# Will this change to a Trainium2 kernel pass its check?

The kernel runs 3 model parts in a row (pythia1b, helium, granmoe) on the 8 cores of one Trainium2 chip. It is written with Tile and Bass and kept as a source tree under src/, which a build step joins into one file. The check builds it, runs it in the instruction-level simulator with the race detector on, and compares the outputs with a reference. The source before the change passes.

## The change

~~~diff
--- a/src/common/exchange.py
+++ b/src/common/exchange.py
@@ -53,9 +53,9 @@
     return Mark(k.ports[name].arrived, k.ports[name].total, None)
 def sent(k, name):
     return Mark(k.ports[name].sent, k.ports[name].own, None)
-def signal(k, name, *after):
+def signal(k, name, buffers, *after):
     port = _open(k, name, after)
-    inst = k.pool.remote_sem_update_broadcast(port.arrived, port.sent)
+    inst = k.pool.remote_sem_update_broadcast(port.arrived, port.sent, release=[k.a[buffer] for buffer in buffers.split()])
     port.total = inst.ins.remote_sem_inc()
 def scatter(k, name, send, recv, *after):
     _send(k, name, recv, send, after, rearrange="R p S t -> S p R t")
--- a/src/granmoe/body.py
+++ b/src/granmoe/body.py
@@ -7,7 +7,7 @@
 from src.helium import finish as h_finish
 def decode(k):
     k.act.preload_act_table_set("natural_log_exp_and_others")
-    lane_1 = h_body.down_lane(k, 1, ("dve", "act", "act", "act", "dve", "act", "dve", "act"))
+    lane_1 = h_body.down_lane(k, 1, ("act",))
     lane_0 = h_finish.fold_on_dve(k, 0)
     squared = project.inputs(k, 6)
     take(lane_1, 2)
--- a/src/granmoe/prepare.py
+++ b/src/granmoe/prepare.py
@@ -46,6 +46,7 @@
         k.hold(on, *k.stream.marks("v_stage"))
         by_lane = k.a["v_past"][:, lane].rearrange("p (b e) -> p b e", b=SEQS)
         k.values_made += (k.done(engine, copy(by_lane[:, seqs], source[:, lane, seqs])),)
+        yield
 def _turned(k, w, outs):
     by_cos, by_sin = (k.a["f_tmp"][:, n, :].rearrange("p (d h e) -> p d h e", d=TILES, h=2) for n in range(2))
     k.hold(k.dve, k.now("dve"))
@@ -72,8 +73,8 @@
     k.hold(k.dve, k.loaded["g_wv"])
     yield from _gained(k, k.a["g_wv"], (k.a["f_v"], k.a["f_v"]))
 def cross_output(k):
-    k.hold(k.dve, k.loaded["g_wo"])
     for q in range(4):
         here, there = slice(32 * q, 32 * q + 32), slice(32 * (q ^ 2), 32 * (q ^ 2) + 32)
         k.output_crossed = k.done("dve", k.dve.tensor_copy(k.a["g_wo"][here, 1, :], k.a["g_wo"][there, 0, :]))
+        yield
 
--- a/src/granmoe/project.py
+++ b/src/granmoe/project.py
@@ -9,9 +9,10 @@
     k.pool.memset(k.a["g_x"], 0.0)
     k.cleared = k.settle("pool", k.pool.memset(k.a["g_mix"], 0.0))
 def keep_residual(k):
+    k.hold(k.pool, arrival(k, "y"))
     for j in range(2):
-        k.hold(k.pool, arrival(k, f"y{j}"))
-        k.kept[j] = k.done("pool", k.pool.tensor_copy(k.a["y_last"][:, j], k.a[f"recv_y{j}"][:, 0:4, HALF - SEQS :]))
+        last = k.a["recv_y"][:, 0:4, (j + 1) * HALF - SEQS : (j + 1) * HALF]
+        k.kept = k.done("pool", k.pool.tensor_copy(k.a["y_last"][:, j], last))
 def inputs(k, bank):
     k.bank(bank)
     out = k.a.f32(bank, P, TILES * SEQS)
--- a/src/helium/body.py
+++ b/src/helium/body.py
@@ -1,5 +1,7 @@
 from src.common import exchange
 from src.common.exchange import arrival, sent
+from src.common.kit import take
+from src.granmoe import prepare
 from src.helium import down, gate_up, norm
 from src.helium.config import HID_TILES
 ROOT_BANK = 1
@@ -12,11 +14,13 @@
         if f == 1:
             norm.root(k, ROOT_BANK)
             k.act.preload_act_table_set("silu_and_others")
-            exchange.signal(k, "read", k.root_summed)
+            exchange.signal(k, "read", "recv_x", k.root_summed)
+    crossed = prepare.cross_output(k)
     for f in range(HID_TILES):
         filled = gate_up.product(k, f, 1)
         gate_up.scale(k, f, filled)
         gate_up.join(k, f)
+        take(crossed, f // 2 % 2)
     k.gate_up_done = k.now("pe")
 def decoded_parts(k):
     k.hold(k.act, sent(k, "part_a"))
--- a/src/helium/gate_up.py
+++ b/src/helium/gate_up.py
@@ -1,6 +1,7 @@
 from src.common.kit import ACT, ALU
 from src.common.shapes import HALF
 from src.helium.config import tile_rows
+from src.helium.norm import of_tile
 BANKS = (0, 2, 3, 4, 5, 6, 7)
 def _weights(k, name, i, lane, f):
     if name == "w_gate":
@@ -19,7 +20,7 @@
             w, loaded = _weights(k, ("w_gate", "h_up")[which], i, lane, f)
             k.hold(k.pe, loaded)
             first, last = lane == i == 0, lane == 1 and i == 7
-            inst = k.pe.matmul(out, w, k.a[f"recv_y{lane}"][:, i, :], start=first and which == 0, stop=last, skip_group_check=True)
+            inst = k.pe.matmul(out, w, of_tile(k, i, lane), start=first and which == 0, stop=last, skip_group_check=True)
     return k.done("pe", inst)
 def scale(k, f, filled):
     rows = tile_rows(f)
--- a/src/helium/norm.py
+++ b/src/helium/norm.py
@@ -5,21 +5,25 @@
 from src.common.shapes import CORES, HALF, P
 from src.helium.config import WIDTH
 from src.pythia1b.plan import GAIN_H
-def scale_input(k, lane):
-    k.hold(k.dve, k.squared[lane], k.kept[lane])
+def squares(k, n):
+    k.hold(k.act, arrival(k, "y"))
+    half = k.a["recv_y"][:, 4 * n : 4 * n + 4].rearrange("p i f -> p (i f)")
+    k.squared = k.done("act", k.act.activation(k.a[f"h_sq{n}"].rearrange("p r t -> p (r t)"), half, ACT.Square))
+def scale_input(k):
+    k.hold(k.dve, k.squared, k.kept)
     for i in range(CORES):
-        y, gain = k.a[f"recv_y{lane}"][:, i, :], k.a["gains"][:, GAIN_H + 2 * i + lane : GAIN_H + 2 * i + lane + 1]
-        k.scaled[lane] = k.done("dve", k.dve.tensor_scalar(y, y, gain, None, ALU.mult))
-def squares(k, lane):
-    k.hold(k.act, arrival(k, f"y{lane}"))
-    k.squared[lane] = k.done("act", k.act.activation(k.a[f"h_sq{lane}"], k.a[f"recv_y{lane}"], ACT.Square))
+        for j in range(2):
+            gain = k.a["gains"][:, GAIN_H + 2 * i + j : GAIN_H + 2 * i + j + 1]
+            k.scaled = k.done("dve", k.dve.tensor_scalar(of_tile(k, i, j), of_tile(k, i, j), gain, None, ALU.mult))
+def of_tile(k, i, lane):
+    return k.a["recv_y"][:, i, lane * HALF : (lane + 1) * HALF]
 def add_squares(k):
-    lane_0, lane_1 = k.a["h_sq0"], k.a["h_sq1"]
-    exact = lane_1.rearrange("p r t -> p (r t)").bitcast(F32).rearrange("p (r t) -> p r t", r=4)
-    k.hold(k.dve, *k.squared)
-    k.settle("dve", k.dve.tensor_tensor(lane_0, lane_0, lane_1, ALU.add))
-    k.settle("dve", k.dve.tensor_tensor(exact, lane_0[:, 0:4], lane_0[:, 4:8], ALU.add))
-    k.square_sums = k.done("dve", k.dve.tensor_tensor(lane_0[:, 0:2], exact[:, 0:2], exact[:, 2:4], ALU.add))
+    half_0, half_1 = k.a["h_sq0"], k.a["h_sq1"]
+    exact = half_1.rearrange("p r t -> p (r t)").bitcast(F32).rearrange("p (r t) -> p r t", r=4)
+    k.hold(k.dve, k.squared)
+    k.settle("dve", k.dve.tensor_tensor(half_0, half_0, half_1, ALU.add))
+    k.settle("dve", k.dve.tensor_tensor(exact, half_0[:, 0:4], half_0[:, 4:8], ALU.add))
+    k.square_sums = k.done("dve", k.dve.tensor_tensor(half_0[:, 0:2], exact[:, 0:2], exact[:, 2:4], ALU.add))
 def root(k, bank):
     k.bank(bank)
     k.hold(k.pe, k.square_sums)
--- a/src/pythia1b/finish.py
+++ b/src/pythia1b/finish.py
@@ -17,16 +17,12 @@
                     out = k.a[to][there, :, at + P * m : at + P * m + QUAD]
                     k.residual_turned = k.done("dve", k.dve.transpose(out, rows[:, m]))
         yield
-def _add(k, half, lane, parts):
-    bias, x = k.a["bias"][:, B_OUT + lane : B_OUT + lane + 1], k.a[f"x_{half}"][:, lane, :]
+def fold(k, half):
+    k.hold(k.dve, arrival(k, f"part_{half}"))
+    take(sum_parts(k, k.a["recv_p"]))
     k.hold(k.dve, k.residual_turned, k.now("dve"))
-    return k.done("dve", k.dve.scalar_tensor_tensor(k.a[f"own_{half}"][:, lane, :], x, bias, parts, ALU.add, ALU.add))
-def fold_b(k, lane):
-    k.hold(k.dve, arrival(k, f"part_b{lane}"))
-    take(sum_parts(k, k.a[f"recv_p{lane}"]))
-    return _add(k, "b", lane, k.a["fold_tmp"][:, 0, :HALF])
-def fold_a(k):
-    k.hold(k.dve, arrival(k, "part_a"))
-    take(sum_parts(k, k.a["recv_pa"]))
-    return [_add(k, "a", j, k.a["fold_tmp"][:, 0, j * HALF : (j + 1) * HALF]) for j in range(2)][-1]
+    for j in range(2):
+        bias, x, parts = k.a["bias"][:, B_OUT + j : B_OUT + j + 1], k.a[f"x_{half}"][:, j, :], k.a["fold_tmp"][:, 0, j * HALF : (j + 1) * HALF]
+        own = k.dve.scalar_tensor_tensor(k.a[f"own_{half}"][:, j, :], x, bias, parts, ALU.add, ALU.add)
+    return k.done("dve", own)
 
--- a/src/pythia1b/plan.py
+++ b/src/pythia1b/plan.py
@@ -26,11 +26,8 @@
     ("x_b", "act", 16896, (P, 2, HALF), BF16, "down_b", "up"),
     ("x_a", "act", 17664, (P, 2, HALF), BF16, "down_b", "decode"),
     ("send_p", "act", 21504, (P, TILES, HALF), BF16, "down_b", "gate_up"),
-    ("recv_p0", "act", 27648, (P, 8, HALF), BF16, "front", "down_a"),
-    ("recv_p1", "act", 30720, (P, 8, HALF), BF16, "front", "down_a"),
-    ("recv_pa", "act", 27648, (P, 8, 2 * HALF), BF16, "gate_up", "decode"),
-    ("recv_y0", "act", 6144, (P, 8, HALF), BF16, "down_b", "gate_up"),
-    ("recv_y1", "act", 9216, (P, 8, HALF), BF16, "down_b", "gate_up"),
+    ("recv_p", "act", 27648, (P, 8, 2 * HALF), BF16, "front", "decode"),
+    ("recv_y", "act", 6144, (P, 8, 2 * HALF), BF16, "down_b", "gate_up"),
     ("own_b", "const", 4096, (P, 2, HALF), BF16, "down_b", "decode"),
     ("own_a", "const", 4864, (P, 2, HALF), BF16, "hdown", "decode"),
     ("fold_tmp", "act", 12288, (P, 2, 2 * HALF), F32, "down_b", "decode"),
--- a/src/pythia1b/second.py
+++ b/src/pythia1b/second.py
@@ -1,5 +1,5 @@
 from src.common import exchange
-from src.common.exchange import arrival, both_lanes, lane_of, row_transfer, sent
+from src.common.exchange import arrival, both_lanes, row_transfer, sent
 from src.common.fold import to_rows
 from src.common.kit import take
 from src.common.shapes import HALF
@@ -17,18 +17,14 @@
     take(prepare.fold_weights(k))
     k.weights_folded = k.now("dve")
 def down(k, half, tiles):
+    if half == "a":
+        k.hold(k.act, sent(k, "part_b"))
     for n, d in enumerate(tiles):
-        if not half:
-            k.hold(k.act, sent(k, f"part_b{d % 2}"))
-        mlp.down_tiles(k, [d], half, slice(0, HALF), 4 + n % 4, k.a["send_p"][:, d : d + 1, :])
+        mlp.down_tiles(k, [d], "ab".index(half), slice(0, HALF), 4 + n % 4, k.a["send_p"][:, d : d + 1, :])
         yield
     k.parts_kept, k.down_done = k.now("act"), k.now("pe")
-def down_half_b(k):
-    for lane in range(2):
-        take(down(k, 1, range(lane, 16, 2)))
-        exchange.scatter(k, f"part_b{lane}", lane_of(k.a["send_p"], lane), k.a[f"recv_p{lane}"], k.parts_kept)
-def send_half_a(k):
-    exchange.scatter(k, "part_a", both_lanes(k.a["send_p"]), k.a["recv_pa"], k.parts_kept, arrival(k, "y1"))
+def send_parts(k, half, *after):
+    exchange.scatter(k, f"part_{half}", both_lanes(k.a["send_p"]), k.a["recv_p"], k.parts_kept, *after)
 def turn_keys(k):
     transposed = [prepare.transpose_keys(k, group, bank) for group, bank in enumerate(KEY_BANKS)]
     k.hold(k.dve, k.weights_folded)
@@ -36,10 +32,9 @@
     for group, bank in enumerate(KEY_BANKS):
         prepare.keep_keys(k, group, bank, transposed[group], ("dve", "act")[group % 2])
     k.keys_made = (k.now("dve"), k.now("act"))
-def gather_half_b(k, lane):
-    folded = finish.fold_b(k, lane)
-    exchange.gather(k, f"y{lane}", k.a["own_b"][:, lane, :], k.a[f"recv_y{lane}"], folded, arrival(k, f"part_b{lane}"), k.keys_read)
-    return folded
+def gather_half_b(k):
+    k.folded_b = finish.fold(k, "b")
+    exchange.gather(k, "y", k.a["own_b"].rearrange("p j t -> p (j t)"), k.a["recv_y"], k.folded_b, arrival(k, "part_b"), k.keys_read)
 def turn_rows(k, half, *ready):
     halves = [(slice(96 * n, 96 * n + 96), k.a["piece"][:, n, :]) for n in range(2)]
     return to_rows(k, k.a[f"own_{half}"], halves, ROWS_BANK, ("act", "act"), *ready)
--- a/src/schedule.py
+++ b/src/schedule.py
@@ -41,23 +41,21 @@
         exchange.all_sent(k)
     store.decoded(k)
 def finish_first(k, section):
-    section.finish("recv_y0", k.scaled[0])
+    section.finish("recv_y", k.scaled)
     section.finish_loads("w_gate")
-    finish_banks(k, section, 0)
-    section.finish("recv_y1", k.scaled[1])
-    finish_banks(k, section, *range(1, 8))
+    finish_banks(k, section, *range(8))
     section.finish("h_sq0", k.square_sums)
     section.finish_loads("h_up_lo h_up_hi h_down v_stage g_wo")
     section.finish("x w_v w_q w_k h_a h_m w_up", k.up_done)
     section.finish("w_o w_down hid_a hid_b mix_t", k.down_done)
     section.finish("send_p", k.parts_kept)
-    section.finish("recv_p0 recv_p1 fold_tmp own_b", k.folded_b)
+    section.finish("recv_p fold_tmp own_b", k.folded_b)
     section.finish("x_own x_a x_b", k.residual_turned)
     section.finish("piece rows_b", k.pieces_b[-1])
     section.finish("k_past", k.keys_read)
     section.finish("keys_t", k.keys_repeated)
     section.finish("f_q f_k f_v", k.weights_folded)
-    section.finish("y_last", k.kept[1])
+    section.finish("y_last", k.kept)
     section.finish("g_x g_mix", k.cleared)
     section.finish("rows_2", k.small["biases"].now())
     section.finish_others(k.up_done)
@@ -65,7 +63,8 @@
     section.finish("h_hid h_root h_tmp0 h_tmp1", k.joined[-1])
     section.finish("h_down recv_x", k.now("pe"))
     finish_banks(k, section, 2, 3, 4, 0)
-    section.finish("w_gate h_up_lo h_up_hi recv_y0 recv_y1", k.gate_up_done)
+    section.finish("w_gate h_up_lo h_up_hi recv_y", k.gate_up_done)
+    section.finish("g_wo", k.output_crossed)
     section.finish("h_sq0", k.root_summed)
     section.finish("send_x", k.shared)
     section.finish("send_h", k.now("dve"), k.now("act"))
@@ -83,7 +82,6 @@
         store.rows_landed(k, section, rows)
     out(k)
 def layer_one(k):
-    k.squared, k.kept, k.scaled = ([None] * 2 for _ in range(3))
     for sp_half, act_half in zip(load.prompt(k, 0), load.prompt(k, 1)):
         k.stream.load(k.sp, *sp_half)
         k.stream.load(k.act, *act_half)
@@ -93,46 +91,50 @@
     vectors.load_own(k)
     k.stream.feed(g_load.projections(k) + g_load.keys(k))
     prompt.projections(k, prompt.front(k))
-    k.stream.feed(h_load.gate(k) + h_load.up_low(k), k.k_filled)
+    k.stream.feed(h_load.gate(k), k.k_filled)
     prompt.attention_and_up(k)
     k.hold(k.pool, k.softmax_done)
     project.clear(k)
     second.up_first_half(k, range(2))
     second.prepare_on_dve(k)
-    second.down_half_b(k)
+    take(second.down(k, "b", range(16)))
+    second.send_parts(k, "b")
     second.turn_keys(k)
     second.up_first_half(k, range(2, 8))
-    k.folded_b = [second.gather_half_b(k, lane) for lane in range(2)][-1]
-    k.stream.feed(h_load.up_high(k) + h_load.down(k) + g_load.output(k), k.up_done, arrival(k, "y1"), sent(k, "y1"))
+    second.gather_half_b(k)
+    k.stream.feed(h_load.up_low(k), arrival(k, "y"), sent(k, "y"))
+    k.stream.feed(h_load.up_high(k) + h_load.down(k) + g_load.output(k), k.up_done)
     prepare.repeat_keys(k)
     project.keep_residual(k)
-    half_a = second.down(k, 0, range(16))
-    take(half_a, 8)
+    half_a = second.down(k, "a", range(16))
+    for n in range(2):
+        take(half_a, 2)
+        h_norm.squares(k, n)
+    take(half_a, 2)
     k.pieces_b = second.turn_rows(k, "b", k.folded_b)
-    second.send_rows(k, "b", *k.pieces_b, arrival(k, "y1"))
+    second.send_rows(k, "b", *k.pieces_b, arrival(k, "y"))
     prepare.load_library(k)
-    for lane in range(2):
-        take(half_a, 2)
-        h_norm.squares(k, lane)
     take(half_a)
-    second.send_half_a(k)
+    second.send_parts(k, "a", arrival(k, "y"))
     k.stream.feed(g_load.values(k), k.down_done)
-    h_norm.scale_input(k, 0)
-    h_norm.scale_input(k, 1)
+    h_norm.scale_input(k)
     h_norm.add_squares(k)
 def layer_two(k):
     h_body.gate_and_up(k)
-    exchange.signal(k, "gated", k.gate_up_done)
+    exchange.signal(k, "gated", "recv_h0 recv_h1 rows_h0 rows_h1", k.gate_up_done)
     prepare.clear_parts(k)
     h_body.decoded_parts(k)
     exchange.gather(k, "x", k.a["send_x"], k.a["recv_x"], k.shared, arrival(k, "read"))
 def end_of_layer_two(k):
-    prepare.sort_values(k)
-    folded_a = finish.fold_a(k)
-    take(h_body.down_lane(k, 0, ("act",)))
+    lane_0, sorted_values = h_body.down_lane(k, 0, ("act",)), prepare.sort_values(k)
+    take(sorted_values, 3)
+    folded_a = finish.fold(k, "a")
+    for _ in range(2):
+        take(lane_0, 2)
+        take(sorted_values, 1)
+    take(lane_0)
     h_body.send_lane(k, 0)
     second.rows_a(k, folded_a)
-    prepare.cross_output(k)
 def layer_three(k):
     g_body.decode(k)
     exchange.to_root(k, [g_finish.parts(k)])
~~~

## Review

The diff merges recv_y0/recv_y1, recv_p0/recv_p1/recv_pa and h_sq users, moves cross_output into gate_and_up, and gives exchange.signal a release list. Which semaphores and ports does src/common/exchange.py use for these names?

~~~text
$ cat -n src/common/exchange.py | sed -n '1,80p'
1	from typing import NamedTuple
2	from concourse.libnrt import PhysicalAddress
3	from concourse.replica_groups import get_dma_mask_from_physical, logical_to_physical_core_id
4	from src.common.order import Mark
5	from src.common.shapes import CORES, OWN
6	NODE_CORES, ALL_ENGINES = 128, 16
7	class Port:
8	    def __init__(self, k, name):
9	        self.arrived, self.sent = (k.tc.alloc_semaphore(f"{kind}_{name}") for kind in ("arrived", "sent"))
10	        self.total, self.own = 0, k.pool.remote_dma_broadcast_local_sem_inc
11	def _open(k, name, after):
12	    port = k.ports[name] = Port(k, name)
13	    k.hold(k.pool, *after)
14	    return port
15	def _send(k, name, out, in_, after, **pattern):
16	    port = _open(k, name, after)
17	    inst = k.pool.remote_dma_broadcast_einops(out, in_, port.arrived, port.sent, **pattern)
18	    port.total = inst.ins.remote_sem_inc()
19	class Job(NamedTuple):
20	    name: str
21	    transfers: list
22	    after: tuple
23	    from_root: bool = True
24	def to_root(k, jobs):
25	    ports = [Port(k, job.name) for job in jobs]
26	    for port, job in zip(ports, jobs):
27	        senders = range(0 if job.from_root else 1, CORES)
28	        port.total, port.own = sum(_engines(r) for r in senders) * len(job.transfers), ALL_ENGINES * len(job.transfers)
29	        k.ports[job.name] = port
30	    for arm in k.pool.switch_core_id(n=NODE_CORES):
31	        rank = arm.logical % CORES
32	        root = PhysicalAddress.from_phys(logical_to_physical_core_id(arm.logical - rank))
33	        mask = get_dma_mask_from_physical(arm.pa.phys, root.phys)
34	        assert mask.bit_count() == _engines(rank)
35	        for port, job in zip(ports, jobs):
36	            for mark in job.after:
37	                k.pool.wait_ge(mark.sem, mark.value)
38	            sent = 0
39	            if rank or job.from_root:
40	                for to, source in job.transfers:
41	                    k.pool.remote_dma(to(rank), source, port.arrived, port.sent, root.pnc, root.rid, mask)
42	                    sent += _engines(rank)
43	            if rank:
44	                k.pool.sem_inc(port.arrived, port.total)
45	            if sent < port.own:
46	                k.pool.sem_inc(port.sent, port.own - sent)
47	def all_sent(k):
48	    for name in k.ports:
49	        k.hold(k.pool, sent(k, name))
50	def _engines(rank):
51	    return ALL_ENGINES if rank < CORES // 2 else 8
52	def arrival(k, name):
53	    return Mark(k.ports[name].arrived, k.ports[name].total, None)
54	def sent(k, name):
55	    return Mark(k.ports[name].sent, k.ports[name].own, None)
56	def signal(k, name, *after):
57	    port = _open(k, name, after)
58	    inst = k.pool.remote_sem_update_broadcast(port.arrived, port.sent)
59	    port.total = inst.ins.remote_sem_inc()
60	def scatter(k, name, send, recv, *after):
61	    _send(k, name, recv, send, after, rearrange="R p S t -> S p R t")
62	def lane_of(ap, lane):
63	    return ap.rearrange("p (i j) t -> p j i t", j=2)[:, lane]
64	def both_lanes(ap):
65	    return ap.rearrange("p (i j) t -> p i (j t)", j=2)
66	def gather(k, name, mine, every, *after):
67	    _send(k, name, every, mine, after, repeat="R p f -> S p R f")
68	def row_transfer(piece, rows):
69	    return lambda rank: rows[:, rank * OWN : (rank + 1) * OWN], piece
~~~

Lines 60 to 67 define scatter and gather, which the diff uses for the parts and for y. signal at lines 56 to 59 has no release list, and lines 11 to 14 open the ports of signal, scatter and gather with a fresh semaphore pair. The moved cross_output is driven by take(crossed, f // 2 % 2), a call whose count may be 0. What does take in src/common/kit.py do with a count of 0, and how does hold behave?

~~~text
$ cat -n src/common/kit.py | sed -n '1,80p'
1	from itertools import islice
2	from concourse import mybir
3	from src.common.order import ENGINES, Bank, Count, Section, hold
4	from src.common.stream import Stream
5	ALU = mybir.AluOpType
6	ACT = mybir.ActivationFunctionType
7	class Kit:
8	    def __init__(self, tc, arena, ins, outs):
9	        self.tc, self.nc, self.a, self.ins, self.outs = tc, tc.nc, arena, ins, outs
10	        self.pe, self.act, self.dve = tc.nc.tensor, tc.nc.scalar, tc.nc.vector
11	        self.pool, self.sp = tc.nc.gpsimd, tc.nc.sync
12	        self.counts = {name: Count(self, "count_" + name) for name in ENGINES}
13	        self.banks = [Bank(b) for b in range(8)]
14	        self.section, self.seen = None, {}
15	        self.stream = Stream(self)
16	        self.small = {name: Count(self, "small_" + name, step=16) for name in ("gains", "trig", "biases", "rest")}
17	        self.loaded, self.ports = {}, {}
18	    def all_counts(self):
19	        return [*self.counts.values(), *self.stream.slots, *self.small.values()]
20	    def open(self, name, ends=("pe", "act", "dve")):
21	        return Section(self, name, ends)
22	    def hold(self, engine, *marks):
23	        hold(self, engine, marks)
24	    def done(self, engine, inst):
25	        return self.counts[engine].mark(inst)
26	    def settle(self, engine, inst):
27	        mark = self.done(engine, inst)
28	        self.hold(getattr(self, engine), mark)
29	        return mark
30	    def now(self, engine):
31	        return self.counts[engine].now()
32	    def bank(self, number):
33	        self.hold(self.pe, *self.banks[number].free)
34	        self.banks[number].free = ()
35	    def release(self, number, *marks):
36	        self.banks[number].free += marks
37	def take(steps, n=99):
38	    for _ in islice(steps, n):
39	        pass
~~~

Lines 37 to 39 show that take with 0 advances nothing, and takes with 1 advance to one yield. Lines 22 to 23 pass hold to src.common.order. The count of steps of cross_output depends on HID_TILES in helium. What is that constant in src/helium/config.py, imported by src/helium/body.py?

~~~text
$ cat -n src/helium/config.py | sed -n '1,30p'
1	HIDDEN = 880
2	HID_TILES = 7
3	WIDTH = 2048
4	def tile_rows(f):
5	    return min(128, HIDDEN - 128 * f)
~~~

The diff feeds h_up_low after the y marks and h_up_high, h_down and output after k.up_done, and moves the section finishes. What do the phases in src/schedule.py look like, and in which order do the finishes stand?

~~~text
$ cat -n src/schedule.py | sed -n '1,80p'
1	from src.common import consts, exchange, store, vectors
2	from src.common.exchange import arrival, row_transfer, sent
3	from src.common.kit import take
4	from src.common.shapes import OWN
5	from src.granmoe import body as g_body
6	from src.granmoe import finish as g_finish
7	from src.granmoe import load as g_load
8	from src.granmoe import prepare
9	from src.granmoe import project
10	from src.helium import body as h_body
11	from src.helium import load as h_load
12	from src.helium import norm as h_norm
13	from src.pythia1b import finish, load, norm, prompt, second
14	def run(k):
15	    with k.open("constants", ends=("pool",)):
16	        consts.emit(k)
17	        norm.constants(k)
18	        prepare.constants(k)
19	    with k.open("first") as section:
20	        layer_one(k)
21	        finish_first(k, section)
22	    stored(k, "rows_b", store.prompt_b)
23	    with k.open("middle") as section:
24	        forget_first(k)
25	        layer_two(k)
26	        finish_middle(k, section)
27	    with k.open("second") as section:
28	        forget_middle(k)
29	        end_of_layer_two(k)
30	        layer_three(k)
31	        section.finish("rows_a", k.pieces_a[-1])
32	        section.finish("rows_h0", k.pieces_h[0])
33	        section.finish("rows_h1", k.pieces_h[1])
34	        section.finish("recv_z", k.part_z)
35	        section.finish("g_rows", k.residual_kept)
36	    stored(k, "rows_a", store.prompt_a)
37	    stored(k, "rows_h0", store.helium_0)
38	    stored(k, "rows_h1", store.helium_1)
39	    with k.open("final"):
40	        g_finish.rows(k, 0)
41	        exchange.all_sent(k)
42	    store.decoded(k)
43	def finish_first(k, section):
44	    section.finish("recv_y0", k.scaled[0])
45	    section.finish_loads("w_gate")
46	    finish_banks(k, section, 0)
47	    section.finish("recv_y1", k.scaled[1])
48	    finish_banks(k, section, *range(1, 8))
49	    section.finish("h_sq0", k.square_sums)
50	    section.finish_loads("h_up_lo h_up_hi h_down v_stage g_wo")
51	    section.finish("x w_v w_q w_k h_a h_m w_up", k.up_done)
52	    section.finish("w_o w_down hid_a hid_b mix_t", k.down_done)
53	    section.finish("send_p", k.parts_kept)
54	    section.finish("recv_p0 recv_p1 fold_tmp own_b", k.folded_b)
55	    section.finish("x_own x_a x_b", k.residual_turned)
56	    section.finish("piece rows_b", k.pieces_b[-1])
57	    section.finish("k_past", k.keys_read)
58	    section.finish("keys_t", k.keys_repeated)
59	    section.finish("f_q f_k f_v", k.weights_folded)
60	    section.finish("y_last", k.kept[1])
61	    section.finish("g_x g_mix", k.cleared)
62	    section.finish("rows_2", k.small["biases"].now())
63	    section.finish_others(k.up_done)
64	def finish_middle(k, section):
65	    section.finish("h_hid h_root h_tmp0 h_tmp1", k.joined[-1])
66	    section.finish("h_down recv_x", k.now("pe"))
67	    finish_banks(k, section, 2, 3, 4, 0)
68	    section.finish("w_gate h_up_lo h_up_hi recv_y0 recv_y1", k.gate_up_done)
69	    section.finish("h_sq0", k.root_summed)
70	    section.finish("send_x", k.shared)
71	    section.finish("send_h", k.now("dve"), k.now("act"))
72	    section.finish("recv_z", k.parts_cleared)
73	    section.finish_others(k.gate_up_done)
74	def finish_banks(k, section, *numbers):
75	    for n in numbers:
76	        section.finish(f"bank{n}", *k.banks[n].free)
77	def forget_first(k):
78	    k.residual_turned = k.square_sums = k.cleared = k.keys_repeated = None
79	def forget_middle(k):
80	    k.joined, k.parts_cleared = [None] * len(k.joined), None
~~~

HID_TILES is 7, so f runs 0 to 6 and f // 2 % 2 gives 0, 0, 1, 1, 0, 0, 1: three steps for four blocks. Other risks are the send and receive tiles reused by the merged parts, the feed order, the release of g_wo and the lost hold on its load. Does src/helium/body.py hold anything else that advances or bounds this work?

~~~text
$ cat -n src/helium/body.py | sed -n '1,70p'
1	from src.common import exchange
2	from src.common.exchange import arrival, sent
3	from src.helium import down, gate_up, norm
4	from src.helium.config import HID_TILES
5	ROOT_BANK = 1
6	DOWN_BANKS = (2, 3, 4, 0)
7	def gate_and_up(k):
8	    k.joined, k.gated = [None] * HID_TILES, [None] * HID_TILES
9	    k.act.preload_act_table_set("natural_log_exp_and_others")
10	    for f in range(HID_TILES):
11	        gate_up.product(k, f, 0)
12	        if f == 1:
13	            norm.root(k, ROOT_BANK)
14	            k.act.preload_act_table_set("silu_and_others")
15	            exchange.signal(k, "read", k.root_summed)
16	    for f in range(HID_TILES):
17	        filled = gate_up.product(k, f, 1)
18	        gate_up.scale(k, f, filled)
19	        gate_up.join(k, f)
20	    k.gate_up_done = k.now("pe")
21	def decoded_parts(k):
22	    k.hold(k.act, sent(k, "part_a"))
23	    k.hold(k.dve, sent(k, "part_a"))
24	    down.last_tokens(k, ROOT_BANK, range(6))
25	    down.product(k, 0, DOWN_BANKS[-1], range(6))
26	    filled = down.last_tokens(k, ROOT_BANK, range(6, 7))
27	    down.keep_last(k, ROOT_BANK, filled)
28	    down.keep_part(k, 0, DOWN_BANKS[-1], down.product(k, 0, DOWN_BANKS[-1], range(6, 7)), "act")
29	def down_lane(k, lane, engines):
30	    for n, d in enumerate(range(2 - lane, 16, 2)):
31	        bank = DOWN_BANKS[(n + 7 * lane) % 4]
32	        down.keep_part(k, d, bank, down.product(k, d, bank, range(HID_TILES)), engines[n % len(engines)])
33	        yield
34	def send_lane(k, lane):
35	    send = exchange.lane_of(k.a["send_h"], lane)
36	    exchange.scatter(k, f"part_h{lane}", send, k.a[f"recv_h{lane}"], k.now("act"), k.now("dve"), arrival(k, "gated"))
~~~

Where in src/ is g_wo placed, loaded, finished and read, and does anything besides cross_output write its index 1?

~~~text
$ grep -rnE 'g_wo|output_crossed|cross_output|recv_y|recv_p' src
src/schedule.py:44:    section.finish("recv_y0", k.scaled[0])
src/schedule.py:47:    section.finish("recv_y1", k.scaled[1])
src/schedule.py:50:    section.finish_loads("h_up_lo h_up_hi h_down v_stage g_wo")
src/schedule.py:54:    section.finish("recv_p0 recv_p1 fold_tmp own_b", k.folded_b)
src/schedule.py:68:    section.finish("w_gate h_up_lo h_up_hi recv_y0 recv_y1", k.gate_up_done)
src/schedule.py:135:    prepare.cross_output(k)
src/pythia1b/plan.py:29:    ("recv_p0", "act", 27648, (P, 8, HALF), BF16, "front", "down_a"),
src/pythia1b/plan.py:30:    ("recv_p1", "act", 30720, (P, 8, HALF), BF16, "front", "down_a"),
src/pythia1b/plan.py:31:    ("recv_pa", "act", 27648, (P, 8, 2 * HALF), BF16, "gate_up", "decode"),
src/pythia1b/plan.py:32:    ("recv_y0", "act", 6144, (P, 8, HALF), BF16, "down_b", "gate_up"),
src/pythia1b/plan.py:33:    ("recv_y1", "act", 9216, (P, 8, HALF), BF16, "down_b", "gate_up"),
src/pythia1b/finish.py:26:    take(sum_parts(k, k.a[f"recv_p{lane}"]))
src/pythia1b/finish.py:30:    take(sum_parts(k, k.a["recv_pa"]))
src/pythia1b/second.py:29:        exchange.scatter(k, f"part_b{lane}", lane_of(k.a["send_p"], lane), k.a[f"recv_p{lane}"], k.parts_kept)
src/pythia1b/second.py:31:    exchange.scatter(k, "part_a", both_lanes(k.a["send_p"]), k.a["recv_pa"], k.parts_kept, arrival(k, "y1"))
src/pythia1b/second.py:41:    exchange.gather(k, f"y{lane}", k.a["own_b"][:, lane, :], k.a[f"recv_y{lane}"], folded, arrival(k, f"part_b{lane}"), k.keys_read)
src/granmoe/body.py:33:    warm_wide(k, 5, 4, k.a["g_wo"][:, 0, :512])
src/granmoe/project.py:14:        k.kept[j] = k.done("pool", k.pool.tensor_copy(k.a["y_last"][:, j], k.a[f"recv_y{j}"][:, 0:4, HALF - SEQS :]))
src/granmoe/plan.py:13:    ("g_wo", "w2", 28672, (P, 2, 1024), BF16, "down_a", "final"),
src/granmoe/prepare.py:74:def cross_output(k):
src/granmoe/prepare.py:75:    k.hold(k.dve, k.loaded["g_wo"])
src/granmoe/prepare.py:78:        k.output_crossed = k.done("dve", k.dve.tensor_copy(k.a["g_wo"][here, 1, :], k.a["g_wo"][there, 0, :]))
src/granmoe/attend.py:74:            rows, w = out[PADDED * i : PADDED * (i + 1), :], k.a["g_wo"][:, g, 256 * i : 256 * i + 256]
src/granmoe/load.py:21:    return [("g_wo", k.a["g_wo"][:, 0, :], k.ins["granmoe_w_o"][:, :])]
src/helium/norm.py:11:        y, gain = k.a[f"recv_y{lane}"][:, i, :], k.a["gains"][:, GAIN_H + 2 * i + lane : GAIN_H + 2 * i + lane + 1]
src/helium/norm.py:15:    k.squared[lane] = k.done("act", k.act.activation(k.a[f"h_sq{lane}"], k.a[f"recv_y{lane}"], ACT.Square))
src/helium/gate_up.py:22:            inst = k.pe.matmul(out, w, k.a[f"recv_y{lane}"][:, i, :], start=first and which == 0, stop=last, skip_group_check=True)
~~~

Body lines 16 to 20 add no other step, and the grep shows load.py line 21 filling index 0 alone and cross_output at prepare.py line 78 as the writer of index 1. Does the reader at attend.py line 74 touch partitions 96 to 127 of index 1, the rows of the missing fourth copy?

~~~text
$ cat -n src/granmoe/attend.py | sed -n '50,95p'
50	    ready = k.done("dve", both)
51	    for bank in banks:
52	        k.release(bank, ready)
53	def mix(k, bank):
54	    k.bank(bank)
55	    k.hold(k.pe, *k.values_made)
56	    out, p = k.a.f32(bank, P, 48), k.a["g_p"]
57	    for pair in range(PAIRS):
58	        for lane in range(LANES):
59	            v, weights = k.a["v_past"][:, lane, P * pair : P * (pair + 1)], p[:ROWS, lane, 4 * pair : 4 * pair + 4]
60	            last = k.pe.matmul(out[:, 4 * pair : 4 * pair + 4], v, weights, start=lane == 0, stop=lane == LANES - 1)
61	    tmp = k.a["g_tmp"]
62	    k.hold(k.dve, k.done("pe", last), k.now("dve"))
63	    added = k.settle("dve", k.dve.tensor_tensor(tmp[:, 2, :], tmp[:, 1, :], out, ALU.add))
64	    k.release(bank, added)
65	    mixed = k.a["g_mix"][:, :PAIRS].rearrange("p r a g -> p (r a g)")
66	    return k.done("dve", k.dve.tensor_tensor(mixed, tmp[:, 2, :], tmp[:, 0, :], ALU.mult))
67	def output(k, bank, mixed):
68	    k.bank(bank)
69	    k.hold(k.pe, mixed)
70	    out = k.a.f32(bank, P, 256)
71	    for i in range(4):
72	        for g in range(2):
73	            weights = k.a["g_mix"][:, :, :, g].rearrange("p r a -> p (r a)")
74	            rows, w = out[PADDED * i : PADDED * (i + 1), :], k.a["g_wo"][:, g, 256 * i : 256 * i + 256]
75	            last = k.pe.matmul(rows, weights, w, start=g == 0, stop=g == 1)
76	    k.hold(k.act, k.done("pe", last))
77	    kept = k.done("act", k.act.copy(k.a["recv_z"][:, 0, :], out))
78	    k.release(bank, kept)
79	    return kept
~~~

g_wo lies at w2 offset 28672. Which tiles lie in region w2 and until when, and what is PADDED, so that the bytes of the missing copy can be told as unwritten or left by an earlier tensor?

~~~text
$ grep -rnE '"w2"|PADDED|HEAD_ROWS *=|"w", [0-9]+|"act", [0-9]+, \(' src
src/common/arena.py:7:ZONES = {"const": (0, 6656), "w1": (6656, 61568), "w2": (68224, 32768), "w3": (100992, 40960), "act": (141952, 70400)}
src/common/store.py:3:from src.granmoe.config import PADDED, SEQS
src/common/store.py:20:        (k.act, k.sp)[i // 2].dma_start(out=k.outs[2][:, 256 * i : 256 * i + 256], in_=k.a["g_out"][PADDED * i : PADDED * i + SEQS, :])
src/pythia1b/plan.py:10:    ("w_up", "w2", 0, (P, 2, 8192), BF16, "front", "up"),
src/pythia1b/plan.py:13:    ("hid_b", "act", 0, (P, 8, HALF), BF16, "attend", "down_b"),
src/pythia1b/plan.py:14:    ("hid_a", "act", 3072, (P, 8, HALF), BF16, "down_b", "down_a"),
src/pythia1b/plan.py:15:    ("q_t", "act", 6144, (P, 2, T), BF16, "qk", "attend"),
src/pythia1b/plan.py:16:    ("k_t", "act", 7680, (P, 2, T), BF16, "qk", "attend"),
src/pythia1b/plan.py:17:    ("trig_raw", "act", 9216, (32, 2, T // 32, 32), BF16, "front", "qk"),
src/pythia1b/plan.py:18:    ("junk", "act", 12288, (P, 2048), BF16, "front", "front"),
src/pythia1b/plan.py:19:    ("v_r", "act", 13824, (P, 3, OWN), BF16, "qk", "attend"),
src/pythia1b/plan.py:20:    ("probs", "act", 11520, (P, 3, T), BF16, "attend", "attend"),
src/pythia1b/plan.py:21:    ("probs_t", "act", 9216, (P, 3, T), BF16, "attend", "attend"),
src/pythia1b/plan.py:22:    ("mix_t", "act", 15360, (P, 2, T), BF16, "attend", "down_a"),
src/pythia1b/plan.py:23:    ("rope_tab", "act", 16896, (64, 2, T), BF16, "front", "attend"),
src/pythia1b/plan.py:24:    ("rope_tmp", "act", 18432, (64, 2, T), F32, "attend", "attend"),
src/pythia1b/plan.py:25:    ("x_own", "act", 66176, (P, 3, OWN), BF16, "front", "down_b"),
src/pythia1b/plan.py:26:    ("x_b", "act", 16896, (P, 2, HALF), BF16, "down_b", "up"),
src/pythia1b/plan.py:27:    ("x_a", "act", 17664, (P, 2, HALF), BF16, "down_b", "decode"),
src/pythia1b/plan.py:28:    ("send_p", "act", 21504, (P, TILES, HALF), BF16, "down_b", "gate_up"),
src/pythia1b/plan.py:29:    ("recv_p0", "act", 27648, (P, 8, HALF), BF16, "front", "down_a"),
src/pythia1b/plan.py:30:    ("recv_p1", "act", 30720, (P, 8, HALF), BF16, "front", "down_a"),
src/pythia1b/plan.py:31:    ("recv_pa", "act", 27648, (P, 8, 2 * HALF), BF16, "gate_up", "decode"),
src/pythia1b/plan.py:32:    ("recv_y0", "act", 6144, (P, 8, HALF), BF16, "down_b", "gate_up"),
src/pythia1b/plan.py:33:    ("recv_y1", "act", 9216, (P, 8, HALF), BF16, "down_b", "gate_up"),
src/pythia1b/plan.py:36:    ("fold_tmp", "act", 12288, (P, 2, 2 * HALF), F32, "down_b", "decode"),
src/pythia1b/plan.py:37:    ("piece", "act", 67712, (96, 2, OWN), BF16, "down_a", "decode"),
src/pythia1b/plan.py:38:    ("rows_b", "act", 36864, (96, 2, 2048), BF16, "down_a", "gate_up"),
src/pythia1b/plan.py:43:    ("rows_2", "act", 68736, (15, OWN), BF16, "front", "decode"),
src/granmoe/config.py:14:PADDED = 32
src/granmoe/plan.py:3:from src.granmoe.config import COLUMNS, HEAD, LANES, NEW, PADDED, PAIRS, ROWS, SEQS, TILES
src/granmoe/plan.py:6:    ("k_past", "act", 36864, (ROWS, SEQS, LANES * HEAD), BF16, "front", "up"),
src/granmoe/plan.py:9:    ("g_wq", "act", 49152, (P, TILES, 2 * HEAD), BF16, "front", "down_b"),
src/granmoe/plan.py:10:    ("g_wk", "act", 51200, (P, TILES, HEAD), BF16, "front", "down_b"),
src/granmoe/plan.py:11:    ("g_wv", "act", 52224, (P, TILES, HEAD), BF16, "front", "down_b"),
src/granmoe/plan.py:12:    ("f_tmp", "act", 53248, (P, 2, TILES * HEAD), F32, "front", "down_b"),
src/granmoe/plan.py:13:    ("g_wo", "w2", 28672, (P, 2, 1024), BF16, "down_a", "final"),
src/granmoe/plan.py:14:    ("keys_t", "act", 49152, (P, PAIRS, COLUMNS), BF16, "up", "decode"),
src/granmoe/plan.py:15:    ("f_q", "act", 57984, (P, TILES, 2, 2 * HEAD), BF16, "front", "decode"),
src/granmoe/plan.py:16:    ("f_k", "act", 62080, (P, TILES, 2 * HEAD), BF16, "front", "decode"),
(60 lines in all)
~~~

attend.py line 74 reads w over every partition and both g, so partitions 96 to 127 of index 1 are read. w_up spans w2 bytes 0 to 32768 per partition and covers index 1 at 30720 to 32768. How does src/common/arena.py place tiles: is g_wo a tensor of its own over those bytes?

~~~text
$ cat -n src/common/arena.py | sed -n '1,75p'
1	import math
2	from contextlib import contextmanager
3	from concourse import mybir
4	BF16, F32 = mybir.dt.bfloat16, mybir.dt.float32
5	WIDTH = {BF16: 2, F32: 4}
6	PHASES = ("front", "qk", "attend", "down_b", "up", "down_a", "gate_up", "hdown", "decode", "final")
7	ZONES = {"const": (0, 6656), "w1": (6656, 61568), "w2": (68224, 32768), "w3": (100992, 40960), "act": (141952, 70400)}
8	TOTAL = 212736
9	BANKS = 8
10	class Buffer:
11	    def __init__(self, name, zone, offset, shape, dtype, first, last):
12	        self.name, self.shape, self.dtype = name, shape, dtype
13	        self.bytes = math.prod(shape[1:]) * WIDTH[dtype]
14	        self.start = ZONES[zone][0] + offset
15	        self.span = range(PHASES.index(first), PHASES.index(last) + 1)
16	        assert offset % 32 == 0 and offset + self.bytes <= ZONES[zone][1], f"{name}: does not fit its zone"
17	    def clashes(self, other):
18	        bytes_meet = self.start < other.start + other.bytes and other.start < self.start + self.bytes
19	        return bytes_meet and self.span.start < other.span.stop and other.span.start < self.span.stop
20	class Arena:
21	    def __init__(self, nc, base, banks, plans):
22	        self.nc, self.base, self.bank = nc, base, banks
23	        self.buffers = {}
24	        for plan in plans:
25	            for row in plan:
26	                new = Buffer(*row)
27	                assert new.name not in self.buffers, f"{new.name}: placed twice"
28	                for old in self.buffers.values():
29	                    assert not new.clashes(old), f"{new.name} and {old.name} share bytes in one phase"
30	                self.buffers[new.name] = new
31	        self.tensors, self.touched = {}, set()
32	    def __getitem__(self, name):
33	        self.touched.add(name)
34	        return self.whole(name)
35	    def whole(self, name):
36	        if name.startswith("bank"):
37	            return self.bank[int(name[4:])][:, :]
38	        if name not in self.tensors:
39	            b = self.buffers[name]
40	            self.tensors[name] = self.nc.alloc_sbuf_tensor_at(name, list(b.shape), b.dtype, offset=self.base + b.start)
41	        return self.tensors[name][tuple(slice(None) for _ in self.buffers[name].shape)]
42	    def f32(self, bank, parts, *dims):
43	        self.touched.add(f"bank{bank}")
44	        flat = self.bank[bank][:parts, : math.prod(dims)]
45	        return _shaped(flat, dims)
46	    def bf16(self, bank, parts, *dims):
47	        self.touched.add(f"bank{bank}")
48	        n = math.prod(dims)
49	        flat = self.bank[bank][:parts, : (n + 1) // 2].bitcast(BF16)
50	        return _shaped(flat[:, :n], dims)
51	def _shaped(flat, dims):
52	    if len(dims) == 1:
53	        return flat
54	    names = "abcd"[: len(dims)]
55	    pattern = f"p ({' '.join(names)}) -> p {' '.join(names)}"
56	    return flat.rearrange(pattern, **dict(zip(names[1:], dims[1:])))
57	@contextmanager
58	def open_arena(nc, plans):
59	    from contextlib import ExitStack
60	    with ExitStack() as stack:
61	        base = -(-nc.sbuf_base // 32) * 32
62	        stack.enter_context(nc.sbuf_tensor("arena_slab", [128, TOTAL // 4], F32))
63	        banks = [stack.enter_context(nc.psum_tensor(f"bank{b}", [128, 512], F32)) for b in range(BANKS)]
64	        yield Arena(nc, base, banks, plans)
~~~

Whether the moved cross_output and the added finish of g_wo block or lose an order depends on Section and hold, imported in kit.py line 3. How do finish, finish_loads and hold in src/common/order.py order a tile across sections?

~~~text
$ cat -n src/common/order.py | sed -n '1,80p'
1	from typing import NamedTuple
2	ENGINES = ("pe", "act", "dve", "pool", "sp")
3	class Mark(NamedTuple):
4	    sem: object
5	    value: int
6	    section: str | None
7	class Count:
8	    def __init__(self, k, name, step=1):
9	        self.k, self.sem, self.step, self.value = k, k.tc.alloc_semaphore(name), step, 0
10	    def mark(self, inst):
11	        inst.then_inc(self.sem, self.step)
12	        self.value += self.step
13	        return self.now()
14	    def now(self):
15	        return Mark(self.sem, self.value, self.k.section.name)
16	class Bank:
17	    def __init__(self, number):
18	        self.number, self.free = number, ()
19	class Past(dict):
20	    def __missing__(self, name):
21	        return None
22	class Section:
23	    def __init__(self, k, name, ends):
24	        self.k, self.name, self.ends, self.finished = k, name, ends, {}
25	    def finish(self, names, *marks):
26	        for name in names.split():
27	            self.finished[name] = marks
28	    def finish_others(self, mark):
29	        rest = [name for name in self.k.a.touched if name not in self.finished and not name.startswith("bank")]
30	        self.finish(" ".join(rest), mark)
31	    def finish_loads(self, names):
32	        for name in names.split():
33	            self.finished[name] = self.k.stream.marks(name)
34	    def __enter__(self):
35	        k = self.k
36	        assert k.section is None
37	        k.section, k.seen = self, {}
38	        for count in k.all_counts():
39	            count.value = 0
40	        for bank in k.banks:
41	            bank.free = ()
42	        k.a.touched.clear()
43	        k.loaded = Past()
44	        self.done = {}
45	        k.tc.no_sync_barrier()
46	        self.critical = k.tc.tile_critical(name=self.name, done=self.done)
47	        self.critical.__enter__()
48	        return self
49	    def __exit__(self, kind, value, trace):
50	        k = self.k
51	        if kind is None:
52	            self.list_done()
53	        k.section = None
54	        stop = self.critical.__exit__(kind, value, trace)
55	        if kind is None:
56	            k.tc.no_sync_barrier()
57	        return stop
58	    def list_done(self):
59	        k = self.k
60	        ends = [k.counts[name].now() for name in self.ends if k.counts[name].value]
61	        lists = {(m.sem, m.value): [] for marks in self.finished.values() for m in marks}
62	        free = {f"bank{b.number}": b.free for b in k.banks}
63	        for name in sorted(k.a.touched):
64	            marks = self.finished.get(name) or free.get(name) or ends
65	            for mark in marks:
66	                assert mark.section == self.name, f"{name}: finished at a mark of section {mark.section}"
67	                lists.setdefault((mark.sem, mark.value), []).append(k.a.whole(name))
68	        for c in k.all_counts():
69	            if c.value:
70	                lists.setdefault((c.sem, c.value), [])
71	        self.done.update(lists)
72	def hold(k, engine, marks):
73	    for mark in marks:
74	        if mark is None:
75	            continue
76	        assert mark.section in (None, k.section.name), f"a mark of section {mark.section} is waited for in {k.section.name}"
77	        key = (id(engine), id(mark.sem))
78	        if k.seen.get(key, 0) < mark.value:
79	            engine.wait_ge(mark.sem, mark.value)
80	            k.seen[key] = mark.value
~~~

Arena line 40 allocates each buffer as its own tensor at fixed bytes, and order.py lists a touched tile's marks at section end. Index 1 rows 96 to 127 still hold w_up bytes. Do the libraries show a check that rejects reads of bytes unwritten by the present tensor, rather than letting old values through?

~~~text
$ grep -rnE '[Uu]ninit|[Ss]tale|never written|unwritten|not written|bad read|another tensor|last_writer|alloc_sbuf_tensor_at' lib/concourse
(library or docs, not printed)
~~~

Whether the simulator rejects old bytes stays to be weighed. For the feed now ordered by k.up_done and the step counts of sort_values: where do h_up_hi, h_up_lo, h_down, w_gate, h_sq and the v tiles lie, and how many yields does sort_values make?

~~~text
$ grep -rnE '\("(h_[a-z0-9_]+|w_[a-z]+|v_past|v_stage|x|recv_x|recv_h[01]|send_[xh]|rows_h[01])", "|def (sort_values|feed|_sort)|seqs, |for (lane|engine).* in |SORT|w_up|"v_past"' src
src/main.py:14:        "pythia1b_w_up": COLUMNS, "pythia1b_b_up": VECTOR, "pythia1b_w_down": ROWS, "pythia1b_b_down": VECTOR,
src/main.py:15:        "helium_w_gate": COLUMNS, "helium_w_up": COLUMNS, "helium_w_down": ROWS,
src/schedule.py:51:    section.finish("x w_v w_q w_k h_a h_m w_up", k.up_done)
src/schedule.py:105:    k.folded_b = [second.gather_half_b(k, lane) for lane in range(2)][-1]
src/schedule.py:114:    for lane in range(2):
src/common/stream.py:17:    def feed(self, loads, *after, **dma):
src/common/stream.py:20:    def feed_beside_sends(self, loads, *after):
src/pythia1b/mlp.py:9:    k.hold(k.pe, k.loaded[f"w_up{d // 4}"], k.h_m_ready[d])
src/pythia1b/mlp.py:10:    cols = by_tile(k.a["w_up"], LANES)[:, d, :].rearrange("p (q g) -> p g q", g=HID_TILES)[:, f, :]
src/pythia1b/plan.py:4:    ("x", "w1", 0, (P, 3, 2048), BF16, "front", "front"),
src/pythia1b/plan.py:5:    ("w_v", "w1", 12288, (P, 2, 2048), BF16, "front", "qk"),
src/pythia1b/plan.py:6:    ("w_q", "w1", 20480, (P, 2, 2048), BF16, "front", "qk"),
src/pythia1b/plan.py:7:    ("w_k", "w1", 28672, (P, 2, 2048), BF16, "front", "qk"),
src/pythia1b/plan.py:8:    ("h_a", "w1", 36864, (P, TILES, T), BF16, "front", "qk"),
src/pythia1b/plan.py:9:    ("h_m", "w1", 49280, (P, TILES, T), BF16, "front", "up"),
src/pythia1b/plan.py:10:    ("w_up", "w2", 0, (P, 2, 8192), BF16, "front", "up"),
src/pythia1b/plan.py:11:    ("w_o", "w3", 0, (P, 2, 2048), BF16, "front", "down_a"),
src/pythia1b/plan.py:12:    ("w_down", "w3", 8192, (P, 8, 2048), BF16, "front", "down_a"),
src/pythia1b/load.py:9:    for name in ("w_v", "w_q", "w_k"):
src/pythia1b/load.py:14:    w = rows_by_block(k.ins["pythia1b_w_up"], 2, LANES)
src/pythia1b/load.py:16:    return [(f"w_up{i}", k.a["w_up"][:, block, cols], w[:, block, cols]) for i, (block, cols) in enumerate(parts)]
src/pythia1b/second.py:27:    for lane in range(2):
src/granmoe/plan.py:7:    ("v_stage", "w3", 8192, (ROWS, SEQS, LANES * HEAD), BF16, "gate_up", "decode"),
src/granmoe/plan.py:8:    ("v_past", "w3", 20480, (ROWS, LANES, SEQS * HEAD), BF16, "hdown", "decode"),
src/granmoe/prepare.py:20:        for lane in range(LANES):
src/granmoe/prepare.py:41:def sort_values(k):
src/granmoe/prepare.py:44:    for lane, seqs, engine in ((0, every, "dve"), (1, every, "dve"), (2, first, "dve"), (2, rest, "act"), (3, every, "act")):
src/granmoe/prepare.py:47:        by_lane = k.a["v_past"][:, lane].rearrange("p (b e) -> p b e", b=SEQS)
src/granmoe/attend.py:11:    for lane in range(LANES):
src/granmoe/attend.py:38:    for lane in range(LANES):
src/granmoe/attend.py:58:        for lane in range(LANES):
src/granmoe/attend.py:59:            v, weights = k.a["v_past"][:, lane, P * pair : P * (pair + 1)], p[:ROWS, lane, 4 * pair : 4 * pair + 4]
src/granmoe/load.py:9:    source, loads = _past(k, "v_past"), []
src/granmoe/load.py:16:    for name, to in (("w_q", "g_wq"), ("w_k", "g_wk"), ("w_v", "g_wv")):
src/helium/plan.py:5:    ("w_gate", "w1", 0, (P, 8, 2 * HIDDEN), BF16, "attend", "gate_up"),
src/helium/plan.py:6:    ("h_up_lo", "w1", 28160, (P, 6, 2 * HIDDEN), BF16, "attend", "gate_up"),
src/helium/plan.py:7:    ("h_up_hi", "w1", 49280, (P, 2, 2 * HIDDEN), BF16, "down_a", "gate_up"),
src/helium/plan.py:8:    ("h_down", "w2", 0, (P, 7, 2048), BF16, "down_a", "hdown"),
src/helium/plan.py:9:    ("h_sq0", "act", 18432, (P, 8, HALF), BF16, "down_a", "gate_up"),
src/helium/plan.py:10:    ("h_sq1", "act", 45056, (P, 8, HALF), BF16, "down_a", "gate_up"),
(55 lines in all)
~~~

The library grep named an uninitialized-read switch at timeline_sim.py line 176 but did not show how old bytes are judged. The src grep showed five entries in the loop of sort_values, and the diff adds one yield to each, matching takes of 3, 1 and 1. The grep also showed h_up_hi in w1 and h_down in w2. Does the check stop at the missing fourth copy of g_wo?

## Verdict

1. cross_output leaves the second section, where it ran whole, and becomes a generator with four yields, one for each q. gate_and_up alone advances it, by take(crossed, f // 2 % 2).
2. HID_TILES is 7 (config.py:2), so f = 0 to 6 gives counts 0, 0, 1, 1, 0, 0, 1. kit.py:37-39 advances nothing for 0. Three steps run: q = 0, 1, 2. The copy for q = 3, partitions 96 to 127 of index 1, is never issued.
3. The load (granmoe/load.py:21) fills index 0 only. attend.py:71-75 multiplies over all partitions with g = 1, so it reads those rows. Their bytes, w2 30720 to 32768, last belonged to w_up (pythia1b/plan.py:10), a tensor of its own (arena.py:40).
4. Load order: finish_loads (schedule.py:50) lists g_wo's marks at the end of the first section and the middle section touches the tile, so the dropped hold is likely covered by Tile.
5. recv_p and recv_y cover the old bytes and phases. Part a still waits for arrival of y, which each core sends after its fold.
6. sort_values has five steps, and 3 + 1 + 1 are taken.
7. Open: the early feed after k.up_done, the writers of send_p, and the release list of signal; likely harmless.
8. Step 3 weighs most. The simulator likely reports the read of rows not written in g_wo; if old bytes passed, wrong values would follow.

Forecast: bad read.

## The check

~~~text
tile_stack_pythia1b_helium_granmoe.py: 42 modules, 1690 lines
E   concourse.bass_interp.WorkerFailure: Worker process crashed during simulation: 1 (exit code 1), 3 (exit code 1), 4 (exit code 1), 5 (exit code 1), 7 (exit code 1)
E   Worker 1 raised RuntimeError: Attempt to read data for sbuf tensor timed_kernel/g_wo_1506 (id: 71) accessed memory that's potentially conflicting with
E     - timed_kernel/w_up_167 (debug: Some(OpDebugInfo(OpDebugInfoData { op_name: None, tensorizer_id: None, filename: Some("tile_stack_pythia1b_helium_granmoe.py"), lineno: Some(43), bass_funcname: Some("common_arena__Arena.whole"), kernel_name: Some("test_tile_stack_pythia1b_helium_granmoe:timed_kernel"), 
E    [len(self.mem_ids) = 105]
E   caused by RuntimeError: in instruction I-4569: OpDebugInfo(OpDebugInfoData { op_name: None, tensorizer_id: None, filename: Some("tile_stack_pythia1b_helium_granmoe.py"), lineno: Some(608), bass_funcname: Some("granmoe_attend__output"), kernel_name: Some("test_tile_stack_pythia1b_helium_granmoe:timed_kernel"), 
E   (The other workers' errors are in this exception's `raised`, and on stderr.)
1 failed
~~~

## Finding the cause

The check stopped on a read of g_wo in granmoe_attend output that meets w_up bytes. Does the changed src/granmoe/prepare.py make exactly the copies of the diff, so that one final step after the loop in gate_and_up would finish them and set k.output_crossed before schedule finishes g_wo?

~~~text
$ cat -n src/granmoe/prepare.py | sed -n '38,81p'
38	def clear_parts(k):
39	    k.hold(k.pool, k.gate_up_done)
40	    k.parts_cleared = k.settle("pool", k.pool.memset(k.a["recv_z"], 0.0))
41	def sort_values(k):
42	    source, k.values_made = k.a["v_stage"].rearrange("p b (l e) -> p l b e", l=LANES), ()
43	    every, first, rest = slice(0, SEQS), slice(0, SEQS // 2), slice(SEQS // 2, SEQS)
44	    for lane, seqs, engine in ((0, every, "dve"), (1, every, "dve"), (2, first, "dve"), (2, rest, "act"), (3, every, "act")):
45	        on, copy = (k.dve, k.dve.tensor_copy) if engine == "dve" else (k.act, k.act.copy)
46	        k.hold(on, *k.stream.marks("v_stage"))
47	        by_lane = k.a["v_past"][:, lane].rearrange("p (b e) -> p b e", b=SEQS)
48	        k.values_made += (k.done(engine, copy(by_lane[:, seqs], source[:, lane, seqs])),)
49	        yield
50	def _turned(k, w, outs):
51	    by_cos, by_sin = (k.a["f_tmp"][:, n, :].rearrange("p (d h e) -> p d h e", d=TILES, h=2) for n in range(2))
52	    k.hold(k.dve, k.now("dve"))
53	    for n, product in enumerate((by_cos, by_sin)):
54	        trig = k.a["g_trig"][:, n, :].unsqueeze(1).unsqueeze(1).broadcast_to([P, TILES, 2, 32])
55	        yield k.done("dve", k.dve.tensor_tensor(product, w.rearrange("p d (h e) -> p d h e", h=2), trig, ALU.mult))
56	    c, s = by_cos, by_sin
57	    k.hold(k.dve, k.now("dve"))
58	    yield k.done("dve", k.dve.tensor_tensor(c[:, :, 0, :], c[:, :, 0, :], s[:, :, 1, :], ALU.subtract))
59	    yield k.done("dve", k.dve.tensor_tensor(c[:, :, 1, :], c[:, :, 1, :], s[:, :, 0, :], ALU.add))
60	    k.hold(k.dve, k.now("dve"))
61	    yield from _gained(k, k.a["f_tmp"][:, 0, :].rearrange("p (d m) -> p d m", d=TILES), outs)
62	def _gained(k, w, outs):
63	    gain = k.a["gains"][:, GAIN_G : GAIN_G + TILES].unsqueeze(2).broadcast_to([P, TILES, HEAD])
64	    for copy, out in enumerate(outs):
65	        yield k.done("dve", k.dve.tensor_tensor(out[:, :, copy * HEAD : (copy + 1) * HEAD], w, gain, ALU.mult))
66	def fold_weights(k):
67	    k.hold(k.dve, k.biases_made, k.loaded["g_wq"])
68	    f_q = [k.a["f_q"][:, :, g, :] for g in range(2)]
69	    for g in range(2):
70	        yield from _turned(k, k.a["g_wq"][:, :, g * HEAD : (g + 1) * HEAD], (f_q[g], f_q[1 - g]))
71	    k.hold(k.dve, k.loaded["g_wk"])
72	    yield from _turned(k, k.a["g_wk"], (k.a["f_k"], k.a["f_k"]))
73	    k.hold(k.dve, k.loaded["g_wv"])
74	    yield from _gained(k, k.a["g_wv"], (k.a["f_v"], k.a["f_v"]))
75	def cross_output(k):
76	    for q in range(4):
77	        here, there = slice(32 * q, 32 * q + 32), slice(32 * (q ^ 2), 32 * (q ^ 2) + 32)
78	        k.output_crossed = k.done("dve", k.dve.tensor_copy(k.a["g_wo"][here, 1, :], k.a["g_wo"][there, 0, :]))
79	        yield
~~~

Lines 75 to 79 make four copies, one per yield, with k.output_crossed set by each, so a final take after the loop issues q = 3 before schedule finishes g_wo. Does the check pass once that last copy is issued?

The message names g_wo read in granmoe_attend output where w_up bytes remain. attend.py line 74 reads all 128 partitions of g_wo index 1, which cross_output at prepare.py lines 75 to 79 writes in four copies of 32 partitions. The line of the change take(crossed, f // 2 % 2) in gate_and_up runs for f = 0 to 6, as HID_TILES is 7, with counts 0, 0, 1, 1, 0, 0, 1. These sum to 3 and take in kit.py lines 37 to 39 does nothing for 0, so the copy for q = 3, partitions 96 to 127, is never issued. Bytes 30720 to 32768 of w2 there still come from w_up, which covers w2 from 0 to 32768.

~~~diff
--- a/src/helium/body.py
+++ b/src/helium/body.py
@@ -21,6 +21,7 @@
         gate_up.scale(k, f, filled)
         gate_up.join(k, f)
         take(crossed, f // 2 % 2)
+    take(crossed)
     k.gate_up_done = k.now("pe")
 def decoded_parts(k):
     k.hold(k.act, sent(k, "part_a"))
~~~

The fourth copy is issued on the vector engine after the last join, index 1 of g_wo is whole before the second section, and the read in output should find bytes of g_wo. The check likely passes; the order of the early feeds was not worked through and is the remaining doubt.

~~~text
tile_stack_pythia1b_helium_granmoe.py: 42 modules, 1691 lines
Relative error of output 0 in the simulator: 4.123e-03
Relative error of output 1 in the simulator: 4.884e-03
Relative error of output 2 in the simulator: 4.925e-03
1 passed
~~~

## Why

In src/helium/body.py the changed gate_and_up advances cross_output by take(crossed, f // 2 % 2). With HID_TILES at 7 the counts are 0, 0, 1, 1, 0, 0, 1, so three of the four copies in src/granmoe/prepare.py are issued. The copy for q = 3, partitions 96 to 127 of index 1 of g_wo, is left out. output in src/granmoe/attend.py reads those partitions, and the check stopped there on g_wo against w_up, which covers the same place in w2. The run with one added line, take(crossed) after the loop, passed with the rest of the change in place, which bears this out.

In these runs the read of g_wo in output failed when three of the four copies into index 1 were issued, and held when all four were issued before it.

Read before the verdict: src/common/exchange.py:1-80, src/common/kit.py:1-80, src/helium/config.py:1-30, src/schedule.py:1-80, src/helium/body.py:1-70, src/granmoe/attend.py:50-95, src/common/arena.py:1-75, src/common/order.py:1-80.
